# Will this change to a Trainium2 kernel pass its check?

The kernel runs 4 model parts in a row (aimv2, gmlpb, mamba370, rnnt) on the 8 cores of one Trainium2 chip. It is written with Tile and Bass and kept as a source tree under src/, which a build step joins into one file. The check builds it, runs it in the instruction-level simulator with the race detector on, and compares the outputs with a reference. The source before the change passes.

## The change

~~~diff
--- a/src/mamba370/sequence.py
+++ b/src/mamba370/sequence.py
@@ -1,7 +1,6 @@
-from src.aimv2.down import first_out, first_pieces
 from src.common.dims import LN_EXP
 from src.common.lanes import Steps
-from src.common.pe import Feed
+from src.common.pe import warm
 from src.common.section import behind, finished, section
 from src.mamba370 import link, steps
 from src.mamba370.mix import Mix
@@ -18,7 +17,7 @@
         p, mix, part = Project(k, s), Mix(k, s, bank[5:7]), Partial(k, s)
         in_order(k, s)
         s.need(nc.sync, "in4")
-        k.stream.issue("rin0")
+        k.stream.issue("rin1")
         rows = biases(k, k.io[0])
         p.dense("3", bank[1])
         steps.sizes(k, s, bank[7])
@@ -89,8 +88,7 @@
         mix.finish(0)
         nc.scalar.preload_act_table_set(LN_EXP)
         s.need(nc.tensor, "behind")
-        left = Feed(first_pieces(k, 1, bank[0], 16))
-        left.take(3)
+        warm(k, bank[0], 3)
         for t in range(4):
             part.product(t, 0)
         mix.join(3)
@@ -107,11 +105,8 @@
             part.product(t, 1)
             part.out(t, *(act if t % 2 else dve))
         k.pe.hold(nc.sync)
-        k.stream.issue("rin1")
-        left.drain()
-        first_out(k, 1, bank[0])
+        k.stream.issue("down12")
         finished(k, ["bank3", "bank4", "bank6"], (k.pe, opened))
-        finished(k, "bank0", (k.dve, k.dve.n))
         for t, b in enumerate((5, 1, 2, 7)):
             finished(k, f"bank{b}", s.at[f"O{t}"])
         finished(k, ["dtap", "dskip"], s.at["K1"])
--- a/src/rnnt/last.py
+++ b/src/rnnt/last.py
@@ -1,4 +1,4 @@
-from src.aimv2.down import release, rest_out, rest_sums
+from src.aimv2.down import first_out, first_pieces, release, rest_out, rest_sums
 from src.common.dims import LN_EXP, SIGMOID
 from src.common.pe import Feed
 from src.common.section import behind, finished, section
@@ -23,7 +23,7 @@
         ready = own.add(k, scale, k.bank[2], k.pe.n, "y2T0")
         driven = drive.drive(k, ready)
         k.pool.hold(nc.vector, padded)
-        at = {}
+        at, left = {}, Feed(first_pieces(k, 1, k.bank[5], 16))
         def between(i):
             if i in LOADS:
                 k.pe.hold(nc.sync)
@@ -32,6 +32,8 @@
                 at["rows"] = own.rows(k, at.get("second", ready), k.bank[2], f"y2T{i // 7}")
             if i in (4, 5):
                 at["sums"] = own.add_up(k, i - 4, k.bank[1])
+                left.take(3)
+                at["left"] = k.pe.n
             rest.take(REST[i])
             if i == 9:
                 at["rest"] = k.pe.n
@@ -42,6 +44,7 @@
             if i in (0, 7):
                 own.rows_out(k, at["rows"], k.bank[2], i // 7)
             if i == 5:
+                first_out(k, 1, k.bank[5], count=at["left"])
                 at["second"] = own.add(k, scale, k.bank[1], at["sums"], "y2T1")
             if i == 9:
                 rest_out(k, k.bank[0], at["rest"], "y0_1")
--- a/src/schedule.py
+++ b/src/schedule.py
@@ -11,15 +11,16 @@
 from src.rnnt.last import last
 from src.rnnt import loads as rnnt_loads
 LOADS = [*gmlpb_loads.POSITION, *aimv2_loads.FIRST, mamba_loads.W_IN[0], gmlpb_loads.W_OUT[0], *mamba_loads.W_IN[1:], *aimv2_loads.DOWN[0],
-         *gmlpb_loads.W_IN, aimv2_loads.DOWN[1][0], gmlpb_loads.W_OUT[1], aimv2_loads.DOWN[1][1], mamba_loads.W_OUT[2], aimv2_loads.DOWN[1][2],
-         *mamba_loads.W_OUT[:2], *rnnt_loads.GATES[2:], *rnnt_loads.GATES[:2], *rnnt_loads.DENSE]
+         *gmlpb_loads.W_IN, aimv2_loads.DOWN[1][0], gmlpb_loads.W_OUT[1], aimv2_loads.DOWN[1][1], mamba_loads.W_OUT[2],
+         *mamba_loads.W_OUT[:2], *rnnt_loads.GATES[2:], *rnnt_loads.GATES[:2], aimv2_loads.DOWN[1][2], *rnnt_loads.DENSE]
 SLOT = [*range(14), 1,
         0, 14, 2, 3,
         4, 5, 6,
         7, 0, 2,
         8, 10, 9,
-        0, 11, 13, 12,
+        0, 13, 12,
         2, 7, 1, 14,
+        11,
         10, 3, 13, 12, 0]
 def run(k):
     attention(k)
~~~

## Review

The diff moves first_pieces and first_out from src/mamba370/sequence.py to src/rnnt/last.py and onto bank 5. The question for this read is how the new hunks sit in src/rnnt/last.py: which banks, holds and order surround left.take(3), at["left"] and the new first_out at i == 5.

~~~text
$ cat -n src/rnnt/last.py | sed -n '1,75p'
1	from src.aimv2.down import release, rest_out, rest_sums
2	from src.common.dims import LN_EXP, SIGMOID
3	from src.common.pe import Feed
4	from src.common.section import behind, finished, section
5	from src.mamba370 import own
6	from src.rnnt import drive, loop, mlp
7	LOADS = {0: "rup0", 2: "rup1", 3: "rdn0", 5: "rdn1"}
8	REST = (1, 1, 1, 1, 0, 0, 1, 1, 1, 1)
9	def last(k):
10	    nc = k.nc
11	    with section(k, "last"):
12	        rest = Feed(rest_sums(k, k.bank[0], 4, 22))
13	        rest.take()
14	        padded = k.pool(nc.gpsimd.memset(k["trC"][:], 0.0))
15	        gained = own.gained(k)
16	        product = Feed(own.w_out(k, gained, k.bank[2]))
17	        product.take()
18	        own.squares(k, gained, 0, k.bank[1])
19	        product.take()
20	        scale = own.scale(k, own.squares(k, gained, 1, k.bank[1]), k.bank[1])
21	        product.drain()
22	        nc.scalar.preload_act_table_set(SIGMOID)
23	        ready = own.add(k, scale, k.bank[2], k.pe.n, "y2T0")
24	        driven = drive.drive(k, ready)
25	        k.pool.hold(nc.vector, padded)
26	        at = {}
27	        def between(i):
28	            if i in LOADS:
29	                k.pe.hold(nc.sync)
30	                k.stream.issue(LOADS[i])
31	            if i in (0, 7):
32	                at["rows"] = own.rows(k, at.get("second", ready), k.bank[2], f"y2T{i // 7}")
33	            if i in (4, 5):
34	                at["sums"] = own.add_up(k, i - 4, k.bank[1])
35	            rest.take(REST[i])
36	            if i == 9:
37	                at["rest"] = k.pe.n
38	                release(k, 0, 1, 2)
39	            if i == 8:
40	                mlp.early(k, ready)
41	        def after(i):
42	            if i in (0, 7):
43	                own.rows_out(k, at["rows"], k.bank[2], i // 7)
44	            if i == 5:
45	                at["second"] = own.add(k, scale, k.bank[1], at["sums"], "y2T1")
46	            if i == 9:
47	                rest_out(k, k.bank[0], at["rest"], "y0_1")
48	        end = loop.loop(k, driven, between, after)
49	        nc.scalar.preload_act_table_set(LN_EXP)
50	        end = mlp.mlp(k, end)
51	        finished(k, "y3", (k.dve, end))
52	        behind(k)
~~~

The hunks of the diff put take(3) calls at i 4 and 5 into src/rnnt/last.py before first_out; in the listing rup0, rup1, rdn0, rdn1 issue at 0, 2, 3, 5. This read follows first_pieces and first_out to src/aimv2/down.py: how many pieces does the feed hold, what do they read, and what does first_out wait on, write and release?

~~~text
$ cat -n src/aimv2/down.py | sed -n '1,75p'
1	from src.common.dims import ABC, ALU, D
2	from src.common.pe import Feed
3	from src.common.section import finished
4	TILES = 22
5	def first_pieces(k, n, bank, lo=0, hi=TILES, cols=slice(0, 512), late=(TILES, 0)):
6	    nc = k.nc
7	    for f in range(lo, hi):
8	        if f == late[0]:
9	            k.dve.hold(nc.tensor, late[1])
10	        k.stream.ready(nc.tensor, f"down{n}{f // 8}")
11	        last = nc.tensor.matmul(bank[0:ABC, cols], k["hid"][:, f, 0:ABC], k[f"down{n}{f // 8}"][:, f % 8, cols], start=f == lo, stop=f == hi - 1)
12	        if f == hi - 1:
13	            k.pe(last)
14	        yield
15	def first_sums(k, *args, **kwargs):
16	    Feed(first_pieces(k, *args, **kwargs)).drain()
17	    return k.pe.n
18	def first_part(k, bank, count):
19	    k.pe.hold(k.nc.vector, count)
20	    finished(k, ["x1_0", "x1p"], (k.dve, k.dve(k.nc.vector.tensor_tensor(k["x1p"][:], bank[0:ABC, :], k["x1_0"][:, 512:1024], ALU.add))))
21	def first_out(k, n, bank, cols=slice(0, 512), count=None):
22	    k.pe.hold(k.nc.vector, count)
23	    place = slice(512 * n + cols.start, 512 * n + cols.stop)
24	    x = k["x1p"][:, cols] if n else k["x1_0"][:, place]
25	    c = k.dve(k.nc.vector.tensor_tensor(k["y0_0"][:, place], bank[0:ABC, cols], x, ALU.add))
26	    finished(k, "y0_0", (k.dve, c))
27	    return c
28	def rest_sums(k, bank, lo, hi):
29	    nc = k.nc
30	    for f in range(lo, hi):
31	        for n in range(2):
32	            k.stream.ready(nc.tensor, f"down{n}{f // 8}")
33	            last = nc.tensor.matmul(bank[D * n:D * n + D, :], k["hid"][:, f, ABC:ABC + D], k[f"down{n}{f // 8}"][:, f % 8, :], start=f == lo, stop=f == hi - 1)
34	        if f == hi - 1:
35	            k.pe(last)
36	        if f % 2:
37	            yield
38	def release(k, *pieces):
39	    for j in pieces:
40	        for n in range(2):
41	            k.stream.release(f"down{n}{j}", k.pe, k.pe.n)
42	def rest_out(k, bank, count, name):
43	    k.pe.hold(k.nc.vector, count)
44	    finished(k, name, (k.dve, k.dve(k.nc.vector.tensor_tensor(k[name][:], bank[:], k["x1_1"][:], ALU.add))))
~~~

Lines 26-48 of src/rnnt/last.py leave the placement of bank 5 users to the loop module. This read opens src/rnnt/loop.py, called at line 48 there: which PSUM banks does the loop write, and where in each pass are between and after called?

~~~text
$ cat -n src/rnnt/loop.py | sed -n '1,70p'
1	from src.common.dims import A, ACT, ALU, SEQ, STEPS
2	from src.common.pe import flip, mm
3	from src.rnnt import drive
4	R, N, Z = 3, 4, 6
5	BACK = ((R, 0), (N, 2), (Z, 1))
6	def _sums(k, bank, i):
7	    if bank == N:
8	        return k.bank[N][:, 4 * A + 4 * SEQ * i:4 * A + 4 * SEQ * (i + 1)].rearrange("p (t b) -> p t b", t=4)
9	    return _slot(drive.sums(k, bank), i)
10	def _slot(t, i):
11	    return t[:, :, SEQ * i:SEQ * i + SEQ]
12	def _back(k, bank, gate, state, i):
13	    out = _sums(k, bank, i)
14	    for t in range(4):
15	        for kt in range(4):
16	            last = mm(k, out[:, t], k[f"rback{kt // 2}"][:, kt % 2, gate, 128 * t:128 * t + 128], state[:, kt, :], False, kt == 3)
17	    return k.pe(last)
18	def first(k, bank):
19	    nc, dve = k.nc, k.dve
20	    view, c = flip(k, bank, k["h0"][:], SEQ, 4)
21	    k.pe.hold(nc.vector, c)
22	    dve(nc.vector.tensor_copy(k["h0T"][:], view))
23	    return dve(nc.vector.tensor_copy(k["state0"][:], view))
24	def early(k, *banks):
25	    k.stream.ready(k.nc.tensor, "rback0", "rback1")
26	    for bank, gate in BACK:
27	        if bank in banks:
28	            _back(k, bank, gate, k["h0T"], 0)
29	def loop(k, driven, between, after):
30	    nc, pe, act, dve = k.nc, k.pe, k.act, k.dve
31	    rg, zg, ng, rn, rn2, gap, part = (k[n] for n in ("rg", "zg", "ng", "rn", "rn2", "gap", "part"))
32	    done, moved = {R: driven["r"], N: driven["n"], Z: driven["z"]}, 0
33	    for i in range(STEPS):
34	        old, new = k[f"state{i % 2}"], k[f"state{1 - i % 2}"]
35	        if i:
36	            dve.hold(nc.tensor, moved)
37	            done = {bank: _back(k, bank, gate, _slot(k["trC"], i - 1), i) for bank, gate in BACK}
38	        pe.hold(nc.scalar, done[R])
39	        c = act(nc.scalar.activation(rg[:], _sums(k, R, i), ACT.Sigmoid))
40	        act.hold(nc.vector, c)
41	        pe.hold(nc.vector, done[N])
42	        dve(nc.vector.tensor_tensor(rn[:], rg[:], _sums(k, N, i), ALU.mult))
43	        dve.hold(nc.vector)
44	        c = dve(nc.vector.tensor_tensor(rn2[:], rn[:], _slot(drive.sums(k, N), i), ALU.add))
45	        dve.hold(nc.scalar, c)
46	        c = act(nc.scalar.activation(ng[:], rn2[:], ACT.Tanh))
47	        pe.hold(nc.scalar, done[Z])
48	        read = act(nc.scalar.activation(zg[:], _sums(k, Z, i), ACT.Sigmoid))
49	        act.hold(nc.vector, c)
50	        dve(nc.vector.tensor_tensor(gap[:], old[:], ng[:], ALU.subtract))
51	        act.hold(nc.vector, read)
52	        dve.hold(nc.vector)
53	        dve(nc.vector.tensor_tensor(part[:], zg[:], gap[:], ALU.mult))
54	        dve.hold(nc.vector)
55	        moved = dve(nc.vector.tensor_tensor(_slot(k["trC"], i), ng[:], part[:], ALU.add))
56	        if i + 1 < STEPS:
57	            dve(nc.vector.tensor_tensor(new[:], ng[:], part[:], ALU.add))
58	        between(i)
59	        after(i)
60	    for h in range(2):
61	        k.stream.release(f"rback{h}", pe, pe.n)
62	    return moved
~~~

In src/mamba370/sequence.py the diff issues rin1 and down12 where rin0 and rin1 were issued, and it reorders LOADS and SLOT in src/schedule.py. This read opens src/common/stream.py, the likely home of k.stream.issue: how does issue pick slots, in what order, and what release does each load wait for?

~~~text
$ cat -n src/common/stream.py | sed -n '1,70p'
1	from src.common.arena import RING, SLOT, SLOTS
2	from src.common.lanes import Lane
3	from src.common.section import finished
4	class Stream:
5	    def __init__(self, k, loads, slots):
6	        self.k, self.loads, self.next = k, loads, 0
7	        self.lane = [Lane(k.tc, f"slot{s}") for s in range(SLOTS + 1)]
8	        self.slot = {load[0]: s for load, s in zip(loads, slots, strict=True)}
9	        self.holder, self.freed = {}, set()
10	        self.credit, self.arrival = {}, {}
11	        k.lanes += self.lane
12	        k.loose |= set(self.lane)
13	    def restart(self):
14	        self.credit, self.arrival = {}, {}
15	    def take(self, engine):
16	        name, shape, _ = self.loads[self.next]
17	        s = self.slot[name]
18	        old = self.holder.get(s)
19	        assert old is None or old in self.freed, f"{name} would overwrite {old}, which is still in use"
20	        for lane, count in self.credit.pop(s, ()):
21	            lane.hold(engine, count)
22	        self.holder[s] = name
23	        self.next += 1
24	        return self.k.place(name, RING + SLOT * s, shape)
25	    def issue(self, upto):
26	        k = self.k
27	        while upto not in self.holder.values() or self.holder[self.slot[upto]] != upto:
28	            name, _, parts = self.loads[self.next]
29	            t, lane = self.take(k.nc.sync), self.lane[self.slot[name]]
30	            for where, src in parts(k):
31	                lane.dma(k.nc.sync.dma_start(out=t[where], in_=src))
32	            self.arrival[name] = lane.n
33	            finished(k, name, (lane, lane.n))
34	    def ready(self, engine, *names):
35	        for name in names:
36	            if name in self.arrival:
37	                self.lane[self.slot[name]].hold(engine, self.arrival[name])
38	    def release(self, name, lane, count, last=True):
39	        s = self.slot[name]
40	        arrived = [(self.lane[s], self.arrival[name])] if name in self.arrival else []
41	        finished(self.k, name, *arrived, (lane, count))
42	        if last:
43	            self.credit[s] = ((lane, count),)
44	            self.freed.add(name)
~~~

Down.py lines 7-14 give six pieces at f 16 to 21, all on down12, with k.pe counted at the sixth; stream.py lines 19 and 28-33 refuse a slot not freed and issue in list order; loop.py lines 5 and 9 use banks 3, 4, 6 plus drive.sums. This read opens src/rnnt/drive.py: which banks does drive.sums return for R, N and Z, and is bank 5 among them?

~~~text
$ cat -n src/rnnt/drive.py | sed -n '1,60p'
1	from src.common.dims import A
2	from src.common.pe import mm
3	from src.common.vectors import column
4	GATES = (("r", 0, 3), ("n", 2, 4), ("z", 1, 6))
5	def sums(k, bank):
6	    return k.bank[bank][:, 0:4 * A].rearrange("p (t a) -> p t a", t=4)
7	def biases(k, names):
8	    for name, gate, bank in GATES:
9	        if name in names:
10	            mm(k, sums(k, bank), k["ident"][:], k["rbias"][:, 4 * gate:4 * gate + 4].unsqueeze(2).to_broadcast([128, 4, A]), True)
11	def bias_columns(k):
12	    return k.dve(k.nc.vector.tensor_copy(k["rbias"][:], column(k, "rnnt_b_in", 12)))
13	def drive(k, ready):
14	    nc, pe, xT = k.nc, k.pe, k["y2T0"]
15	    k.stream.ready(nc.tensor, "rin0", "rin1")
16	    k.dve.hold(nc.tensor, ready)
17	    done = {}
18	    for name, gate, bank in GATES:
19	        out = sums(k, bank)
20	        for t in range(4):
21	            for kt in range(4):
22	                last = mm(k, out[:, t], k[f"rin{kt // 2}"][:, kt % 2, gate, 128 * t:128 * t + 128], xT[:, kt, 0:A], False, kt == 3)
23	        done[name] = pe(last)
24	    for h in range(2):
25	        k.stream.release(f"rin{h}", pe, pe.n)
26	    return done
~~~

Lines 34-44 of src/common/stream.py leave slot safety to the release calls. This read opens src/mamba370/sequence.py around the changed hunks: where does the new rin1 issue stand there?

~~~text
$ cat -n src/mamba370/sequence.py | sed -n '1,80p'
1	from src.aimv2.down import first_out, first_pieces
2	from src.common.dims import LN_EXP
3	from src.common.lanes import Steps
4	from src.common.pe import Feed
5	from src.common.section import behind, finished, section
6	from src.mamba370 import link, steps
7	from src.mamba370.mix import Mix
8	from src.mamba370.partial import Partial
9	from src.mamba370.project import Project, in_order
10	from src.rnnt import drive, loop
11	from src.rnnt.loads import biases
12	EXP = "exp_and_others"
13	def sequence(k):
14	    nc, bank = k.nc, k.bank
15	    act, dve = (nc.scalar, k.act), (nc.vector, k.dve)
16	    with section(k, "mamba_sequence"):
17	        s = Steps(k)
18	        p, mix, part = Project(k, s), Mix(k, s, bank[5:7]), Partial(k, s)
19	        in_order(k, s)
20	        s.need(nc.sync, "in4")
21	        k.stream.issue("rin0")
22	        rows = biases(k, k.io[0])
23	        p.dense("3", bank[1])
24	        steps.sizes(k, s, bank[7])
25	        part.gain()
26	        p.evac("3", *dve)
27	        p.dense("2", bank[2])
28	        steps.logs(k, s, bank[7])
29	        nc.scalar.preload_act_table_set(EXP)
30	        p.dense("0", bank[0])
31	        p.evac("2", *dve)
32	        steps.softplus(k, s)
33	        steps.run(k, s, bank[7])
34	        p.dense("1", bank[1], "E3")
35	        p.evac("0", *act)
36	        steps.parts(k, s, bank[7])
37	        steps.rows(k, s, bank[7])
38	        p.evac("1", *act)
39	        p.conv("2", bank[3])
40	        steps.rows_out(k, s, bank[7])
41	        p.conv("3", bank[4])
42	        p.tanh("2")
43	        mix.spread(0)
44	        p.silu("2")
45	        mix.spread(1)
46	        p.tanh("3")
47	        mix.cut(0)
48	        p.conv("1", bank[3], "U2")
49	        p.silu("3")
50	        mix.near(0)
51	        mix.cut(1)
52	        p.conv("0", bank[4], "U3")
53	        p.tanh("1")
54	        mix.near(1)
55	        link.links(k, s, [bank[2], bank[0], bank[7]])
56	        p.silu("1")
57	        p.tanh("0")
58	        p.dense("z1", bank[1], "E1")
59	        link.diagonal(k, s)
60	        mix.far(0)
61	        p.silu("0")
62	        link.behind(k, s)
63	        mix.acc = bank[3:5]
64	        mix.spread(2)
65	        mix.skip(0, "U1")
66	        link.turn_values(k, s, bank[7], "behind")
67	        mix.far(1)
68	        mix.cut(2)
69	        mix.join(0)
70	        mix.spread(3)
71	        mix.skip(1, "U0")
72	        p.dense("z0", bank[2], "behind")
73	        k.stream.release("wf", k.pe, k.pe.n)
74	        p.tanh("z1")
75	        link.values(k, s, bank[7])
76	        mix.near(2)
77	        mix.product(0)
78	        mix.cut(3)
79	        mix.join(1)
80	        mix.far(2)
~~~

Lines 25-33 of src/common/stream.py issue every load up to the named one. This grep over src/ asks for every stream issue, release, take and restart, and every use of first_out, first_pieces, first_part and x1p.

~~~text
$ grep -rnE 'stream\.(issue|release|take|restart)|release\(k|first_out|first_pieces|first_part|x1p' src
src/aimv2/down.py:5:def first_pieces(k, n, bank, lo=0, hi=TILES, cols=slice(0, 512), late=(TILES, 0)):
src/aimv2/down.py:16:    Feed(first_pieces(k, *args, **kwargs)).drain()
src/aimv2/down.py:18:def first_part(k, bank, count):
src/aimv2/down.py:20:    finished(k, ["x1_0", "x1p"], (k.dve, k.dve(k.nc.vector.tensor_tensor(k["x1p"][:], bank[0:ABC, :], k["x1_0"][:, 512:1024], ALU.add))))
src/aimv2/down.py:21:def first_out(k, n, bank, cols=slice(0, 512), count=None):
src/aimv2/down.py:24:    x = k["x1p"][:, cols] if n else k["x1_0"][:, place]
src/aimv2/down.py:38:def release(k, *pieces):
src/aimv2/down.py:41:            k.stream.release(f"down{n}{j}", k.pe, k.pe.n)
src/aimv2/project.py:28:                k.stream.release(f"wo{j}", k.pe, c)
src/aimv2/plan.py:42:    "x1p": (W + 39808, [ABC, 512], F32),
src/aimv2/dense.py:2:from src.aimv2.down import first_out, first_sums
src/aimv2/dense.py:16:        k.stream.issue("wout0")
src/aimv2/dense.py:23:        k.stream.issue("wpg")
src/aimv2/dense.py:32:        k.stream.take(nc.vector)
src/aimv2/dense.py:40:                k.stream.issue(ISSUE[g])
src/aimv2/dense.py:56:        ready = dense_in.norm_in(k, [(lambda i=i, p=p: first_out(k, 0, *p, counts[i]), p[1]) for i, p in enumerate(pieces)], k.bank[4])
src/aimv2/attention.py:43:        k.stream.issue("gate4")
src/aimv2/attention.py:96:        k.stream.issue("gu5")
src/aimv2/gate_up.py:28:                k.stream.release(f"{m}{f // 4}", k.pe, k.pe.n)
src/aimv2/gate_up.py:30:                k.stream.release("gu5", k.pe, k.pe.n)
src/common/section.py:6:    k.stream.restart()
src/gmlpb/dense_in.py:61:        k.stream.release(f"win{j}", pe, pe.n)
src/gmlpb/dense_out.py:2:from src.aimv2.down import first_part, rest_out, rest_sums
src/gmlpb/dense_out.py:26:                k.stream.issue("down11")
src/gmlpb/dense_out.py:33:            k.stream.release(f"wout{h}", pe, c)
src/gmlpb/dense_out.py:47:        first_part(k, k.bank[7], summed)
src/gmlpb/offset.py:18:        k.stream.release(f"wp{h}", k.pool, c)
src/gmlpb/position.py:14:            k.stream.release(name, k.pool, c)
src/gmlpb/spatial.py:2:from src.aimv2.down import first_pieces
src/gmlpb/spatial.py:23:                        k.stream.issue("wout1")
src/gmlpb/spatial.py:38:        k.first = Feed(first_pieces(k, 1, k.bank[7], 0, 16))
src/mamba370/sequence.py:1:from src.aimv2.down import first_out, first_pieces
src/mamba370/sequence.py:21:        k.stream.issue("rin0")
src/mamba370/sequence.py:73:        k.stream.release("wf", k.pe, k.pe.n)
src/mamba370/sequence.py:92:        left = Feed(first_pieces(k, 1, bank[0], 16))
src/mamba370/sequence.py:110:        k.stream.issue("rin1")
src/mamba370/sequence.py:112:        first_out(k, 1, bank[0])
src/mamba370/sequence.py:126:        k.stream.release("mwos", *s.at["Y3"])
src/mamba370/own.py:48:                        k.stream.release(f"mwo{h}", k.pe, k.pe.n)
src/mamba370/weights.py:19:    k.stream.release(name, dve, dve(last), last=part > 0)
(45 lines in all)
~~~

Drive.py lines 4-6 keep banks 3, 4, 6 and not 5; the sequence.py lines stopped at 80, so the later hunks are still unread; the src/ grep shows x1p placed at W + 39808 by src/aimv2/plan.py line 42. This read opens src/rnnt/mlp.py, called at last.py lines 40 and 50: who else writes or reads bank 5, and what is held?

~~~text
$ cat -n src/rnnt/mlp.py | sed -n '1,80p'
1	from src.common.dims import ACT, ALU, SEQ, STEPS
2	from src.common.pe import mm, warm
3	from src.common.norms import rstd
4	from src.common.vectors import column
5	from src.rnnt.config import DIM, EARLY
6	def _input(k):
7	    return k.bank[7][:, 0:256].rearrange("p (j t) -> p j t", j=4)
8	def _trail(k, lo, hi, last):
9	    for j in range(4):
10	        for kt in range(4):
11	            out = mm(k, _input(k)[:, j, lo:hi], k["rwo"][:, kt, 128 * j:128 * j + 128], k["trC"][:, kt, lo:hi], False, last and kt == 3)
12	    return k.pe(out)
13	def early(k, ready):
14	    k.dve.hold(k.nc.tensor, ready)
15	    k.stream.ready(k.nc.tensor, "rwo")
16	    mm(k, _input(k), k["ident"][:], k["y2T0"][:], True)
17	    _trail(k, 0, EARLY, False)
18	def norm(k, c):
19	    nc, pe, act, dve = k.nc, k.pe, k.act, k.dve
20	    x, wide = _input(k), lambda t: t.unsqueeze(1).to_broadcast([128, 4, 64])
21	    bo = column(k, "rnnt_b_o", 4).unsqueeze(2).to_broadcast([128, 4, 64])
22	    warm(k, k.bank[2], 1)
23	    pe.hold(nc.vector, c)
24	    c = dve(nc.vector.tensor_tensor(k["rxb"][:], x, bo, ALU.add))
25	    dve(nc.vector.tensor_tensor(k["x3"][:], x, bo, ALU.add))
26	    dve.hold(nc.tensor, c)
27	    for j in range(4):
28	        last = nc.tensor.matmul(k.bank[1][:, 0:64], k["ones"][:], k["rxb"][:, j, :], start=j == 0, stop=j == 3)
29	    c = pe(last)
30	    warm(k, k.bank[2], 3)
31	    pe.hold(nc.vector, c)
32	    dve.hold(nc.vector)
33	    c = dve(nc.vector.scalar_tensor_tensor(k["xc"][:], wide(k.bank[1][:, 0:64]), -1 / DIM, k["x3"][:], ALU.mult, ALU.add))
34	    dve.hold(nc.scalar, c)
35	    squared = act(nc.scalar.activation(k["xsq"][:], k["xc"][:], ACT.Square))
36	    low = dve(nc.vector.tensor_tensor(k["xlo"][:], k["x3"][:], k["rxb"][:], ALU.subtract))
37	    dve.hold(nc.vector, c)
38	    for j in range(4):
39	        gained = dve(nc.vector.tensor_scalar(k["xg"][:, j], k["xc"][:, j], column(k, "rnnt_g_m", 4)[:, j:j + 1], None, ALU.mult))
40	    act.hold(nc.tensor, squared)
41	    for j in range(4):
42	        last = nc.tensor.matmul(k.bank[0][:, 0:64], k["ones"][:], k["xsq"][:, j, :], start=j == 0, stop=j == 3)
43	    c = pe(last)
44	    act.hold(nc.vector, rstd(k, k["xrs"][:], k.bank[0][:, 0:64], [(pe, c)], 1 / DIM))
45	    for j in range(2):
46	        _rows(k, j, slice(0, 256), k["ones"][64:65, 0:64], k["bmd"][64:65, 256 * j:256 * j + 256], True)
47	    dve.hold(nc.tensor, low)
48	    for part in ("rxb", "xlo"):
49	        for j in range(4):
50	            _rows(k, j // 2, slice(128 * (j % 2), 128 * (j % 2) + 128), k[part][:, j, :], k["ident"][:], False)
51	    warm(k, k.bank[2], 2)
52	    dve.hold(nc.vector, gained)
53	    g, b = k["xg"], column(k, "rnnt_b_m", 4)
54	    dve(nc.vector.tensor_tensor(g[:], g[:], wide(k["xrs"][:]), ALU.mult))
55	    dve.hold(nc.vector)
56	    for j in range(4):
57	        c = dve(nc.vector.tensor_scalar(k["rhT"][:, j], g[:, j], b[:, j:j + 1], None, ALU.add))
58	    return c
59	def up(k, ready):
60	    nc, pe, act, dve, bias = k.nc, k.pe, k.act, k.dve, column(k, "rnnt_b_mup", 16)
61	    k.stream.ready(nc.tensor, "rup0")
62	    done = []
63	    for g in range(4):
64	        bank = k.bank[2 + g]
65	        if g == 2:
66	            k.stream.ready(nc.tensor, "rup1")
67	        for i in range(4):
68	            f = 4 * g + i
69	            for kt in range(4):
70	                dve.hold(nc.tensor, ready - 3 + kt)
71	                last = nc.tensor.matmul(bank[:, 64 * i:64 * i + 64], k[f"rup{f // 8}"][:, kt, 128 * (f % 8):128 * (f % 8) + 128], k["rhT"][:, kt], start=kt == 0, stop=kt == 3)
72	        c = pe(last)
73	        out = k["rhid"][:, 4 * g:4 * g + 4, :]
74	        if g % 2:
75	            pe.hold(nc.vector, c)
76	            dve.hold(nc.vector)
77	            dve(nc.vector.tensor_tensor(k["rtmp"][:], bank[:, 0:256].rearrange("p (i t) -> p i t", i=4), bias[:, 4 * g:4 * g + 4].unsqueeze(2).to_broadcast([128, 4, 64]), ALU.add))
78	            dve.hold(nc.vector)
79	            done.append((dve, dve(nc.vector.tensor_scalar(out, k["rtmp"][:], 0.0, None, ALU.max))))
80	        else:
~~~

Line 19 of src/common/stream.py refuses a take from a slot whose holder is not freed, and the new first issue is rin1 at line 21 of sequence.py. This read covers the rest of src/mamba370/sequence.py: what releases and holds stand before the second issue, and which users of banks 0 and 5 end there?

~~~text
$ cat -n src/mamba370/sequence.py | sed -n '81,135p'
81	        mix.product(1)
82	        p.silu("z1")
83	        p.tanh("z0")
84	        mix.near(3)
85	        mix.join(2)
86	        mix.far(3)
87	        mix.product(2)
88	        p.silu("z0")
89	        mix.finish(0)
90	        nc.scalar.preload_act_table_set(LN_EXP)
91	        s.need(nc.tensor, "behind")
92	        left = Feed(first_pieces(k, 1, bank[0], 16))
93	        left.take(3)
94	        for t in range(4):
95	            part.product(t, 0)
96	        mix.join(3)
97	        mix.product(3)
98	        s.need(nc.tensor, "F0", "X3")
99	        drive.biases(k, "rz")
100	        loop.early(k, loop.R, loop.Z)
101	        mix.finish(1)
102	        s.need(nc.tensor, "F1")
103	        drive.biases(k, "n")
104	        loop.early(k, loop.N)
105	        opened = k.pe.n
106	        for t in range(4):
107	            part.product(t, 1)
108	            part.out(t, *(act if t % 2 else dve))
109	        k.pe.hold(nc.sync)
110	        k.stream.issue("rin1")
111	        left.drain()
112	        first_out(k, 1, bank[0])
113	        finished(k, ["bank3", "bank4", "bank6"], (k.pe, opened))
114	        finished(k, "bank0", (k.dve, k.dve.n))
115	        for t, b in enumerate((5, 1, 2, 7)):
116	            finished(k, f"bank{b}", s.at[f"O{t}"])
117	        finished(k, ["dtap", "dskip"], s.at["K1"])
118	        finished(k, "gfull", s.at["wo"])
119	        finished(k, "pre", s.at["C0"])
120	        finished(k, "u", s.at["K1"])
121	        finished(k, [f"th{n}" for n in range(4)], s.at["Uz0"])
122	        finished(k, "bmd", (k.io[0], rows))
123	        for f in range(2):
124	            finished(k, f"send5_{f}", s.at[f"F{f}"])
125	            finished(k, f"sendb_{f}", s.at[f"O{2 * f}"], s.at[f"O{2 * f + 1}"])
126	        k.stream.release("mwos", *s.at["Y3"])
127	        behind(k)
~~~

Src/aimv2/plan.py line 42 places x1p at W + 39808, and the moved first_out reads x1p later. This grep asks for the placements in src/ at W or at a base plus an offset from 36000 to 49999, and for the constants: which tile of the mamba370 plan lies near x1p?

~~~text
$ grep -rnE '^    "[a-zA-Z0-9_]+": \((W|W \+ (3[6-9]|4[0-9])[0-9]{3}|[A-Z]+ \+ (3[6-9]|4[0-9])[0-9]{3}),|^(W|RING|SLOT|SLOTS|[A-Z]+) = [A-Z0-9(]' src
src/main.py:10:EIGHT = ("core_a", "core_b", "hbm")
src/aimv2/down.py:4:TILES = 22
src/aimv2/config.py:3:TILES = 10
src/aimv2/plan.py:7:    "hT": (W, [128, 8, T], BF16),
src/aimv2/plan.py:20:    "diag": (W + 47104, [128, 4, 128], BF16),
src/aimv2/plan.py:21:    "nmb0": (W + 48128, [128, 512], BF16),
src/aimv2/plan.py:22:    "nmb1": (W + 49152, [128, 512], BF16),
src/aimv2/plan.py:31:    "x1_0": (W, [ABC, DIM], F32),
src/aimv2/plan.py:40:    "sg0": (W + 39808, [128, 3, OWN], BF16),
src/aimv2/plan.py:41:    "sg1": (W + 40768, [128, 3, OWN], BF16),
src/aimv2/plan.py:42:    "x1p": (W + 39808, [ABC, 512], F32),
src/aimv2/plan.py:44:    "dpart": (W + 39808, [128, 5, D], F32),
src/aimv2/attention.py:15:FRONT = ("SQ0", "SQ1", "RT0", "SC0", "RT1", "T0", "SC1", "T1", "D0", "SQ2", "Wk", "D1", "RT2", "SC2", "k0a", "SQ3", "T2", "Wq", "RT3", "Ek0a",
src/aimv2/attention.py:21:BACK = ("S0_0", "CN0", "S0_1", "B0_0", "B0_1", "M4_0", "X0_0", "R4_0", "V8", "X0_1", "M5_0", "R5_0", "V9", "S0_2", "EV2", "B0_2", "M6_0", "X0_2",
src/aimv2/attend.py:5:PAIRS = ((0, 1), (2, 3))
src/aimv2/attend.py:6:SUMS = (4, 5)
src/aimv2/qkv.py:4:VBANK = (4, 5, 4)
src/aimv2/gate_up.py:6:GROUPS = AHEAD + WHOLE + PART
src/aimv2/gate_up.py:7:LATER = PART
src/common/arena.py:3:KB = 1024
src/common/arena.py:4:TOTAL = 206 * KB
src/common/arena.py:5:CONST = 0
src/common/arena.py:6:RECV = 6 * KB
src/common/arena.py:7:WORK = 22 * KB
src/common/arena.py:8:RING = 86 * KB
src/common/arena.py:9:SLOT = 8 * KB
src/common/arena.py:10:SLOTS = 14
src/common/arena.py:11:EXTRA = RING + SLOT * SLOTS
src/common/dims.py:4:CORES = 8
src/common/vectors.py:7:ROWS = 98
src/common/exchange.py:4:ENGINES = 4 * 16 + 4 * 8
src/gmlpb/config.py:2:TILES = 12
src/gmlpb/plan.py:10:    "goff": (W + 41728, [128, 2, T], F32),
src/gmlpb/plan.py:13:    "brow": (W + 47872, [128, HALF], BF16),
src/gmlpb/spatial.py:8:BANKS = (0, 3, 1, 2)
src/mamba370/partial.py:3:BANKS = ((5, "X2"), (1, "Uz1"), (2, "Uz0"), (7, "vd"))
src/mamba370/config.py:4:BLOCKS = 512
src/mamba370/plan.py:6:    "dtap": (W + 41856, [128, 16, 128], BF16),
src/mamba370/plan.py:7:    "dskip": (W + 45952, [128, 2, 128], BF16),
src/mamba370/plan.py:20:    "run3": (W + 47872, [12, T], BF16),
(54 lines in all)
~~~

The diff moves aimv2_loads.DOWN[1][2] behind the rnnt GATES in LOADS of src/schedule.py. This grep asks for the lists and load entries in every loads file and the schedule: which slot does each of rin1 and down12 take?

~~~text
$ grep -rnE '^(POSITION|FIRST|W_IN|W_OUT|DOWN|GATES|DENSE|LOADS|SLOT|ISSUE)|^ +\*?\[?\(?f?"[a-z0-9{}_]+", \[|for [a-z]+ in .*\]$|^ {7,9}([0-9]+, ?)+|^         \*|^def .*load' src
src/aimv2/dense.py:11:ISSUE = {1: "down01", 2: "win1", 4: "win2", 5: "down10"}
src/aimv2/dense.py:54:        seconds = [k.bank[b] for b in (5, 7, 0)]
src/aimv2/dense.py:65:        banks = [k.bank[b] for b in (3, 1, 2)]
src/aimv2/attention.py:101:        turned = [turn.copy(*at) for at in engines * 2]
src/aimv2/loads.py:10:FIRST = [(f"wo{j}", [128, 4, 1024], _cols("aimv2_w_o", 0, 1024, 512 * j, 512 * j + 512)) for j in range(2)]
src/aimv2/loads.py:12:    FIRST += [(f"{m}{_j}", [128, 8, 512], _cols(f"aimv2_w_{m}", 512 * _j, 512)) for m in ("gate", "up")]
src/aimv2/loads.py:13:FIRST += [("gu5", [128, 2, 8, 256], _two(2560, 256))]
src/aimv2/loads.py:14:DOWN = [[(f"down{n}{j}", [128, 8, 512], _down(n, j, cnt)) for j, cnt in enumerate((8, 8, 6))] for n in range(2)]
src/aimv2/gate_up.py:8:FIRST, LAST, ALL = (0, ABC), (ABC, D), (0, OWN)
src/aimv2/gate_up.py:63:        view = [p[:, 0:width * cnt].rearrange("p (i t) -> p i t", t=width) for p in pair]
src/aimv2/gate_up.py:73:    return [sg_read[g] for g in range(len(GROUPS))]
src/schedule.py:13:LOADS = [*gmlpb_loads.POSITION, *aimv2_loads.FIRST, mamba_loads.W_IN[0], gmlpb_loads.W_OUT[0], *mamba_loads.W_IN[1:], *aimv2_loads.DOWN[0],
src/schedule.py:14:         *gmlpb_loads.W_IN, aimv2_loads.DOWN[1][0], gmlpb_loads.W_OUT[1], aimv2_loads.DOWN[1][1], mamba_loads.W_OUT[2], aimv2_loads.DOWN[1][2],
src/schedule.py:15:         *mamba_loads.W_OUT[:2], *rnnt_loads.GATES[2:], *rnnt_loads.GATES[:2], *rnnt_loads.DENSE]
src/schedule.py:16:SLOT = [*range(14), 1,
src/schedule.py:17:        0, 14, 2, 3,
src/schedule.py:18:        4, 5, 6,
src/schedule.py:19:        7, 0, 2,
src/schedule.py:20:        8, 10, 9,
src/schedule.py:21:        0, 11, 13, 12,
src/schedule.py:22:        2, 7, 1, 14,
src/schedule.py:23:        10, 3, 13, 12, 0]
src/common/section.py:10:        ends = [(lane, lane.n) for lane in k.lanes if lane.n and lane not in k.loose]
src/common/kit.py:9:            return [self[i] for i in range(8)[b]]
src/common/kit.py:16:        self.ins, self.outs = {n: t[:] for n, t in ins.items()}, [o[:] for o in outs]
src/common/kit.py:22:        self.pe, self.act, self.dve, self.pool = self.engine_lanes = [Lane(tc, n) for n in ("pe", "act", "dve", "pool")]
src/common/kit.py:23:        self.io = [Lane(tc, f"io{i}") for i in range(16)]
src/common/outputs.py:10:    return [(part(n), t[D * n:D * n + D, :]) for n in range(2)]
src/common/outputs.py:13:    return [(part(j), t[64 * j:64 * j + A]) for j in range(2)]
src/common/arena.py:9:SLOT = 8 * KB
src/common/arena.py:10:SLOTS = 14
src/common/arena.py:17:        self.bank = [nc.alloc_psum_tensor(f"bank{b}", [128, 512], F32) for b in range(8)]
src/common/stream.py:7:        self.lane = [Lane(k.tc, f"slot{s}") for s in range(SLOTS + 1)]
src/common/vectors.py:5:FIRST = {"gmlpb_g_a0": 0, "gmlpb_b_a0": 4, "mamba370_g_a": 8, "mamba370_g_o": 16, "taps": 32, "rnnt_g_m": 48, "rnnt_b_m": 52, "rnnt_b_mup": 56,
src/common/vectors.py:24:def load(k, lane, pid):
src/gmlpb/config.py:5:    return [(OURS * t, 128)] if t < 8 else [(2 * OURS * (t - 8) + 128 + OURS * i, 64) for i in range(2)]
src/gmlpb/config.py:7:    return [(slice(64 * i, 64 * i + 64), slice(128, 192)) for i in range(2)] if q else [(slice(0, 128), slice(0, 128))]
src/gmlpb/dense_in.py:52:            pieces = [w for f, n in features(u0 + i) for w in _weight(k, f, n)]
src/gmlpb/plan.py:5:WPP = [W + 12352, W + 13888, W + 16640, W + 18176, *(EXTRA + 1536 * i for i in range(4))]
src/gmlpb/loads.py:9:        out = [((slice(0, A), c), rows_a(w, T)[4 * h + c]) for c in range(4)]
(62 lines in all)
~~~

The mlp.py lines show bank 5 written in up at g 3 only in what was read, and sequence.py lines 106-127 show rin1 issued last; the earlier plan grep was cut before src/rnnt. Src/common/arena.py line 11 puts ring slot 14 at EXTRA. This grep asks: which tiles lie at EXTRA under the earlier rin1, which lie near W + 39808 under x1p, and where is y0_0 sent?

~~~text
$ grep -rnE 'W \+ (3[6-9]|40|41)[0-9]{3}|EXTRA|WORK|y0_0' src
src/aimv2/down.py:25:    c = k.dve(k.nc.vector.tensor_tensor(k["y0_0"][:, place], bank[0:ABC, cols], x, ALU.add))
src/aimv2/down.py:26:    finished(k, "y0_0", (k.dve, c))
src/aimv2/plan.py:2:from src.common.arena import CONST, EXTRA, RECV
src/aimv2/plan.py:3:from src.common.arena import WORK as W
src/aimv2/plan.py:17:    **{f"xn{i}": (W + 36864 + 2048 * i, [128, DIM], BF16) for i in range(XN)},
src/aimv2/plan.py:19:    **{f"pT{i}": (W + 38912 + 1024 * i, [128, 512], BF16) for i in range(PT)},
src/aimv2/plan.py:25:    "send1b": (EXTRA + 6144, [128, 8, D], BF16),
src/aimv2/plan.py:36:    "y0_0": (W + 12352, [ABC, DIM], BF16),
src/aimv2/plan.py:40:    "sg0": (W + 39808, [128, 3, OWN], BF16),
src/aimv2/plan.py:41:    "sg1": (W + 40768, [128, 3, OWN], BF16),
src/aimv2/plan.py:42:    "x1p": (W + 39808, [ABC, 512], F32),
src/aimv2/plan.py:44:    "dpart": (W + 39808, [128, 5, D], F32),
src/common/outputs.py:34:        y0, y2, rest, y3 = gather(k, ("y0_all", 768, 1024, _tokens(k["y0_0"], ABC)), ("y2_all", 512, 1024, _tokens(k["y2"], AB)), ("y0_rest", 512, 1024, _last(k["y0_1"])), ("y3_all", 480, 512, _halves(k["y3"])))
src/common/arena.py:7:WORK = 22 * KB
src/common/arena.py:11:EXTRA = RING + SLOT * SLOTS
src/gmlpb/dense_in.py:15:    x, st, xn = k["y0_0"], k["gstats"], k["gxn"]
src/gmlpb/plan.py:1:from src.common.arena import CONST, EXTRA, RECV
src/gmlpb/plan.py:2:from src.common.arena import WORK as W
src/gmlpb/plan.py:5:WPP = [W + 12352, W + 13888, W + 16640, W + 18176, *(EXTRA + 1536 * i for i in range(4))]
src/gmlpb/plan.py:10:    "goff": (W + 41728, [128, 2, T], F32),
src/gmlpb/dense_out.py:35:        added = dve(nc.vector.tensor_tensor(y[:], k.bank[5][0:ABC, :], k["y0_0"][:, 0:512], ALU.add))
src/mamba370/plan.py:1:from src.common.arena import CONST, EXTRA, RECV
src/mamba370/plan.py:2:from src.common.arena import WORK as W
src/mamba370/plan.py:6:    "dtap": (W + 41856, [128, 16, 128], BF16),
src/mamba370/plan.py:35:    "send5_0": (EXTRA + 6144, [128, CORES, AB], BF16),
src/mamba370/plan.py:36:    "send5_1": (EXTRA + 7168, [128, CORES, AB], BF16),
src/rnnt/plan.py:2:from src.common.arena import WORK as W
~~~

Src/rnnt/plan.py shows no tile in the printed offset range and EXTRA holds send5_0 and send5_1 at +6144 and +7168, gmlpb WPP pieces and send1b; outputs.py line 34 gathers y0_0 with y3. Tiles of src/rnnt/plan.py with other starts, and the body of own.py, stay unread. Does the changed kernel pass the check?

## Verdict

1. The change moves six down12 matmuls (f 16 to 21) and first_out from mamba_sequence, bank 0, to passes 4 and 5 of the loop in last, bank 5; down12 now loads after rin1.
2. Bank 5, loop side: loop.py line 5 and drive.py line 4 use banks 3, 4, 6; last.py passes 0, 1, 2 elsewhere.
3. Bank 5 overwrite: mlp.py line 64 takes it at g 3. First_out stands on the vector engine after pass 5, and loop.py line 36 makes the tensor engine wait for moved of later passes, so the overwrite is ordered.
4. Count: the second take(3) reaches f 21, where down.py line 13 counts; at["left"] is read after it, and first_out holds on it.
5. Slots: rin1 is at 14 and down12 at 11, as before. The indexing in drive.py line 22 implies 2 x 3 x 512 elements, 6144 bytes if two bytes each, ending where send5_0 starts (EXTRA + 6144). Down12 is released at pass 9, last.py line 38, after both readers. Its later arrival is likely covered by finished in stream.py line 33.
6. x1p weighs most: it spans W + 39808 to W + 41856, where dtap starts. The grep shows no rnnt tile starting between W + 36000 and W + 41999; one starting lower and reaching in was not read, so this stays open but likely harmless.
7. y0_0 is gathered together with y3 in outputs.py line 34, likely after last. The outcome is a pass.

Forecast: passes.

## The check

~~~text
tile_stack_aimv2_gmlpb_mamba370_rnnt.py: 52 modules, 2275 lines
Relative error of output 0 in the simulator: 3.594e-03
Relative error of output 1 in the simulator: 5.473e-03
Relative error of output 2 in the simulator: 7.301e-03
Relative error of output 3 in the simulator: 8.547e-03
1 passed
~~~

## What the pass rests on

The run passed with relative errors up to 8.547e-03, but shows no cause. In pass 5 of last.py first_out makes the vector engine wait on the pe count at["left"], by down.py line 22. This grep asks where Lane, Feed and hold are defined, to see what a hold on a smaller count waits for.

~~~text
$ grep -rnE 'class (Lane|Feed|Steps)|def (hold|take|__call__|add_up|add|warm|finished|section)\b' src
src/aimv2/scores.py:7:    def take(self, name, reader):
src/common/section.py:3:def section(k, name):
src/common/section.py:18:def finished(k, names, *at):
src/common/stream.py:15:    def take(self, engine):
src/common/lanes.py:1:class Lane:
src/common/lanes.py:6:    def __call__(self, inst, by=1):
src/common/lanes.py:12:    def hold(self, engine, count=None):
src/common/lanes.py:21:    def take(self, *engines):
src/common/lanes.py:30:class Steps:
src/common/lanes.py:39:    def take(self, engine, buffer, reader):
src/common/pe.py:18:class Feed:
src/common/pe.py:21:    def add(self, *pieces):
src/common/pe.py:23:    def take(self, n=1):
src/common/pe.py:37:def warm(k, bank, n, columns=512):
src/mamba370/own.py:50:def add_up(k, piece, bank):
src/mamba370/own.py:57:def add(k, scale, bank, count, name):
~~~

Last.py line 34 and the new lines beside it number the sums of own.add_up before the left pieces. This read of src/mamba370/own.py asks: which count does add_up return, what does it hold, and does add wait on a later tensor count?

~~~text
$ cat -n src/mamba370/own.py | sed -n '30,100p'
30	    for c in range(CORES):
31	        last = mm(k, bank[:, 0:AB], k["ones"][:], k["sq"][:, f, c, :], f == c == 0, f == 1 and c == CORES - 1)
32	    return k.pe(last)
33	def scale(k, count, bank):
34	    return rstd(k, k["mrs"][:], bank[:, 0:AB], [(k.pe, count)], 1 / INNER)
35	def w_out(k, ready, bank):
36	    out = _tiles(bank)
37	    k.stream.ready(k.nc.tensor, "mwo0", "mwo1")
38	    for f in range(2):
39	        k.dve.hold(k.nc.tensor, ready[f][0])
40	        for c in range(CORES):
41	            for t in range(4):
42	                tile = 2 * c + f
43	                last = mm(k, out[:, t], k[f"mwo{tile // 8}"][:, tile % 8, 128 * t:128 * t + 128], k["mg"][:, f, c, :], f == c == t == 0, f == 1 and c == 7)
44	            if c % 4 == 3:
45	                if f == 1 and c == 7:
46	                    k.pe(last)
47	                    for h in range(2):
48	                        k.stream.release(f"mwo{h}", k.pe, k.pe.n)
49	                yield
50	def add_up(k, piece, bank):
51	    out = _tiles(bank)[:, 2 * piece:2 * piece + 2]
52	    for c in range(CORES):
53	        last = mm(k, out, k["ident"][:], k[f"recvb_{piece}"][:, c, :, :], piece == c == 0, c == CORES - 1)
54	    return k.pe(last)
55	def _tiles(bank):
56	    return bank[:, 0:4 * AB].rearrange("p (t a) -> p t a", t=4)
57	def add(k, scale, bank, count, name):
58	    nc, dve, part = k.nc, k.dve, k["mpart"]
59	    k.act.hold(nc.vector, scale)
60	    k.pe.hold(nc.vector, count)
61	    dve(nc.vector.tensor_tensor(part[:], _tiles(bank), k["mrs"][:].unsqueeze(1).to_broadcast([128, 4, AB]), ALU.mult))
62	    dve.hold(nc.vector)
63	    return dve(nc.vector.tensor_tensor(k[name][:], part[:], k["y1T"][:], ALU.add))
64	def rows(k, ready, bank, name):
65	    k.dve.hold(k.nc.tensor, ready)
66	    ps = bank[:].bitcast(BF16)
67	    for t in range(4):
68	        last = k.nc.tensor.transpose(ps[0:AB, 128 * t:128 * t + 128], k[name][:, t, :], k["ident"][:])
69	    return k.pe(last)
70	def rows_out(k, count, bank, half):
71	    k.pe.hold(k.nc.vector, count)
72	    finished(k, "y2", (k.dve, k.dve(k.nc.vector.tensor_copy(k["y2"][:, 512 * half:512 * half + 512], bank[:].bitcast(BF16)[0:AB, 0:512]))))
~~~

The hold in src/aimv2/down.py line 22 goes through the Lane class that src/common/stream.py line 2 imports from src/common/lanes.py. This read asks: does hold with a count wait exactly for that count, and what does it do for None or for a count already met?

~~~text
$ cat -n src/common/lanes.py | sed -n '1,60p'
1	class Lane:
2	    def __init__(self, tc, name):
3	        self.sem, self.n, self.seen = tc.alloc_semaphore(name), 0, {}
4	    def restart(self):
5	        self.n, self.seen = 0, {}
6	    def __call__(self, inst, by=1):
7	        inst.then_inc(self.sem, by)
8	        self.n += by
9	        return self.n
10	    def dma(self, inst):
11	        return self(inst, 16)
12	    def hold(self, engine, count=None):
13	        count = self.n if count is None else count
14	        if count > self.seen.get(engine.engine, 0):
15	            engine.wait_ge(self.sem, count)
16	            self.seen[engine.engine] = count
17	class Ring:
18	    def __init__(self, items):
19	        self.items, self.turn = list(items), -1
20	        self.credit = [None] * len(self.items)
21	    def take(self, *engines):
22	        self.turn += 1
23	        credit = self.credit[self.turn % len(self.items)]
24	        for lane, count in credit or ():
25	            for engine in engines:
26	                lane.hold(engine, count)
27	        return self.items[self.turn % len(self.items)]
28	    def give(self, *credit):
29	        self.credit[self.turn % len(self.items)] = credit
30	class Steps:
31	    def __init__(self, k):
32	        self.k, self.at, self.reader = k, {}, {}
33	    def need(self, engine, *names):
34	        for name in names:
35	            lane, count = self.at[name]
36	            lane.hold(engine, count)
37	    def mark(self, name, lane, inst):
38	        self.at[name] = (lane, lane(inst))
39	    def take(self, engine, buffer, reader):
40	        if buffer in self.reader:
41	            self.need(engine, self.reader[buffer])
42	        self.reader[buffer] = reader
~~~

The class Lane lines answer that hold waits until the semaphore is at least the given count and skips one already seen; add_up counts one step, and the sixth left piece counts the next. No line read orders the bank 5 read after that piece but the count. Does the check still pass when at["left"] is read before left.take(3)?

The count at["left"], read after the second take(3), makes the vector engine wait in down.py line 22 for the matmul of f 21 before first_out reads bank 5. Read one line earlier it equals the count of own.add_up in the same pass, which stands ahead of the matmuls of f 19 to 21 on the tensor engine. The vector engine may then read bank 5 while those matmuls still write it, so the race detector should name a tensor-engine write and a vector-engine read of bank 5.

~~~diff
--- a/src/rnnt/last.py
+++ b/src/rnnt/last.py
@@ -32,8 +32,8 @@
                 at["rows"] = own.rows(k, at.get("second", ready), k.bank[2], f"y2T{i // 7}")
             if i in (4, 5):
                 at["sums"] = own.add_up(k, i - 4, k.bank[1])
+                at["left"] = k.pe.n
                 left.take(3)
-                at["left"] = k.pe.n
             rest.take(REST[i])
             if i == 9:
                 at["rest"] = k.pe.n
~~~

The build likely succeeds, then the simulator should raise PsumBankConflict on bank 5 between a matmul of first_pieces, down.py line 11, and the vector addition of first_out, down.py line 25.

~~~text
tile_stack_aimv2_gmlpb_mamba370_rnnt.py: 52 modules, 2275 lines
E   concourse.bass_interp.WorkerRaceCondition: Worker process crashed during simulation: 1 (exit code 1), 2 (exit code 1), 4 (exit code 1), 5 (exit code 1), 8 (exit code 1)
E   Worker 1 raised bass_rust.PsumBankConflict: PSUM bank conflict (core 0): DVE READ(bank5) and the earlier PE WRITE(bank5) both use PSUM bank 5, partitions 0-31, and nothing orders them: the earlier instruction is PE instruction #1982 and engine DVE is only synchronized with PE instructions through #1979. Two engines may not access one 2048-byte PSUM bank within the same 32-partition quadrant at the same time, reads included and whether or not their bytes overlap (here partitions 0-95 on PE and 0-95 on DVE): the bank is one single-ported RAM per partition and the hardware does not arbitrate. On trn2 the NEFF runs to completion and NRT reports TRAINIUM_NC_ERROR_TYPE_PSUM_COLLISION (NRT_EXEC_COMPLETED_WITH_ERR, code 1004), a colliding read can return corrupted data and a colliding Activation or DVE write is mostly dropped; measured for every pairing of a PE write, an Activation read or write and a DVE read or write in one block, clean across quadrants and across banks. Order the two with a semaphore wait, or put them on different banks. (neuron-cc's scheduler fences such pairs, in a 
E   Prior Instruction I-4147 :  PE Matmult out=[dt.float32@bank5_set:[[512, 96], [1, 512]]] in=[dt.bfloat16@timed_kernel/down12_3501_set+2560:[[4096, 128], [1, 512]], dt.bfloat16@timed_kernel/hid_1549_set+3360:[[3520, 128], [1, 96]]] start_tensor_calc=False stop_tensor_calc=True tile_size=(128, 128) tile_position=(0, 0)  update:S[pe]++1 layer=timed_kernel
E   Current Instruction I-4149 : DVE TensorTensor wait:S[pe]>=252 out=[dt.bfloat16@timed_kernel/y0_0_2066_set+512:[[1024, 96], [1, 512]]] in=[dt.float32@bank5_set:[[512, 96], [1, 512]], dt.float32@timed_kernel/x1p_2640_set:[[512, 96], [1, 512]]] op=AluOpType.add  update:S[dve]++1 layer=timed_kernel
E   Prior WRITE AP: PhysicalAccessPattern(ap=[[512, 96], [1, 512]], offset=0, dtype=dt.float32, dynamic_ap_info=None, memref='bank5', memsetref='bank5_set', shape_register=None, bass_ap=None)
E   Current READ AP: PhysicalAccessPattern(ap=[[512, 96], [1, 512]], offset=0, dtype=dt.float32, dynamic_ap_info=None, memref='bank5', memsetref='bank5_set', shape_register=None, bass_ap=None)
E   Prior Instruction Traceback:
E     File "test_sim_stack_aimv2_gmlpb_mamba370_rnnt.py", line 1161, in test_tile_stack_aimv2_gmlpb_mamba370_rnnt
E       _rtest()
E     File "test_sim_stack_aimv2_gmlpb_mamba370_rnnt.py", line 867, in test_tile_stack_aimv2_gmlpb_mamba370_rnnt
E       _ret = tile_stack_aimv2_gmlpb_mamba370_rnnt_kernel(tc, ins, outs)
E     File "src/main.py:26, in tile_stack_aimv2_gmlpb_mamba370_rnnt_kernel
E       schedule__run(k)
E     File "src/schedule.py:43, in schedule__run
E       rnnt_last__last(k)
E     File "src/rnnt/last.py:51, in rnnt_last__last
E       end = rnnt_loop__loop(k, driven, between, after)
E     File "src/rnnt/loop.py:58, in rnnt_loop__loop
E       between(i)
E     File "src/rnnt/last.py:36, in between
E       left.take(3)
E     File "src/common/pe.py:27, in take
E       next(self.queue[0])
E     File "src/aimv2/down.py:11, in aimv2_down__first_pieces
E       last = nc.tensor.matmul(bank[0:common_dims__ABC, cols], k["hid"][:, f, 0:common_dims__ABC], k[f"down{n}{f // 8}"][:, f % 8, cols], start=f == lo, stop=f == hi - 1)
E   Current Instruction Traceback:
E     File "test_sim_stack_aimv2_gmlpb_mamba370_rnnt.py", line 1161, in test_tile_stack_aimv2_gmlpb_mamba370_rnnt
E       _rtest()
E     File "test_sim_stack_aimv2_gmlpb_mamba370_rnnt.py", line 867, in test_tile_stack_aimv2_gmlpb_mamba370_rnnt
E       _ret = tile_stack_aimv2_gmlpb_mamba370_rnnt_kernel(tc, ins, outs)
E     File "src/main.py:26, in tile_stack_aimv2_gmlpb_mamba370_rnnt_kernel
E       schedule__run(k)
E     File "src/schedule.py:43, in schedule__run
E       rnnt_last__last(k)
E     File "src/rnnt/last.py:51, in rnnt_last__last
E       end = rnnt_loop__loop(k, driven, between, after)
E     File "src/rnnt/loop.py:59, in rnnt_loop__loop
E       after(i)
E     File "src/rnnt/last.py:47, in after
E       aimv2_down__first_out(k, 1, k.bank[5], count=at["left"])
E     File "src/aimv2/down.py:25, in aimv2_down__first_out
E       c = k.dve(k.nc.vector.tensor_tensor(k["y0_0"][:, place], bank[0:common_dims__ABC, cols], x, common_dims__ALU.add))
E   (The other workers' errors are in this exception's `raised`, and on stderr.)
1 failed
~~~

## Why

In src/rnnt/last.py the six down12 matmuls run in passes 4 and 5 into bank 5. The sixth increments the pe semaphore (src/aimv2/down.py line 13), and at["left"], taken after it, is the count on which the vector engine waits in first_out. The changed kernel passed. With at["left"] taken before the second left.take(3), worker 1 raised PsumBankConflict on bank 5: the earlier write is PE instruction #1982, while DVE was synchronized with PE only through #1979. The runs do not isolate bank 5's later reuse in src/rnnt/mlp.py, the slots or x1p. In these runs first_out's read of its bank held with a pe count taken after the last first_pieces matmul, and failed with one taken before the last three.

Read before the verdict: src/rnnt/last.py:1-75, src/aimv2/down.py:1-75, src/rnnt/loop.py:1-70, src/common/stream.py:1-70, src/rnnt/drive.py:1-60, src/mamba370/sequence.py:1-80, src/rnnt/mlp.py:1-80, src/mamba370/sequence.py:81-135.
